# Will this change to a Trainium2 kernel pass its check?

The kernel runs 3 model parts in a row (sdxl, openelm, qwen317) on the 8 cores of one Trainium2 chip. It is written with Tile and Bass and kept as a source tree under src/, which a build step joins into one file. The check builds it, runs it in the instruction-level simulator with the race detector on, and compares the outputs with a reference. The source before the change passes.

## The change

~~~diff
--- a/src/common/mlp.py
+++ b/src/common/mlp.py
@@ -2,27 +2,25 @@
 from src.common.linear import chain
 def hidden(k, banks, hid, tokens, kts, rhs, weight, mts, act, acts, bias=None):
     nc = k.nc
-    for mt, rows in enumerate(mts):
-        cols, a, kw = slice(mt * P, mt * P + rows), acts[mt], {}
-        gate = k.bank(banks, [P, tokens])
-        chain(nc, gate[:rows, :], ((weight(0, n, cols), rhs(n)) for n in range(kts)))
+    for mt, at in enumerate(mts):
+        gate, kw = k.bank(banks, [P, tokens]), {}
+        chain(nc, gate[:], ((weight(0, n, slice(at, at + P)), rhs(n)) for n in range(kts)))
         if bias is not None:
-            kw["bias"] = bias[0][:rows, mt : mt + 1]
-        nc.scalar.activation(a[:rows, :], gate[:rows, :], act, **kw)
+            kw["bias"] = bias[0][:, mt : mt + 1]
+        nc.scalar.activation(acts[mt][:], gate[:], act, **kw)
         yield
-    for mt, rows in enumerate(mts):
-        cols, a = slice(mt * P, mt * P + rows), acts[mt]
+    for mt, at in enumerate(mts):
         up = k.bank(banks, [P, tokens])
-        chain(nc, up[:rows, :], ((weight(1, n, cols), rhs(n)) for n in range(kts)))
+        chain(nc, up[:], ((weight(1, n, slice(at, at + P)), rhs(n)) for n in range(kts)))
         if bias is None:
-            nc.vector.tensor_mul(hid[:rows, mt, :], up[:rows, :], a[:rows, :])
+            nc.vector.tensor_mul(hid[:, mt, :], up[:], acts[mt][:])
         else:
-            nc.vector.scalar_tensor_tensor(out=hid[:rows, mt, :], in0=up[:rows, :], scalar=bias[1][:rows, mt : mt + 1], in1=a[:rows, :], op0=ALU.add, op1=ALU.mult)
+            nc.vector.scalar_tensor_tensor(out=hid[:, mt, :], in0=up[:], scalar=bias[1][:, mt : mt + 1], in1=acts[mt][:], op0=ALU.add, op1=ALU.mult)
         yield
 def down(k, banks, outs, lhs, rhs, mts, cols, engines="av"):
     for c, out in enumerate(outs):
         ps = k.bank(banks, [P, cols])
-        chain(k.nc, ps[:], ((lhs(mt, rows), rhs(c, mt, rows)) for mt, rows in enumerate(mts)))
+        chain(k.nc, ps[:], ((lhs(mt), rhs(c, mt)) for mt in range(mts)))
         k.copy(engines[c % len(engines)], out, ps[:])
         yield
 def run(work):
--- a/src/openelm/config.py
+++ b/src/openelm/config.py
@@ -5,7 +5,7 @@
 KT = WIDTH // 128
 PIECE = WIDTH // 4
 HID = HIDDEN // 8
-MTS = [128, 128, 128, 64]
+MTS = [0, 128, 256, 320]
 EPS = 1e-6
 SCALE = 0.125
 MASKED = -1e30
--- a/src/openelm/ffn.py
+++ b/src/openelm/ffn.py
@@ -6,10 +6,10 @@
     hT, hid, part = k.tile("o_h2T_all"), k.tile(f"o_hid{half}"), k.tile(f"o_part{half}")
     rhs = lambda n: hT[:, :, 32 * n + 16 * half : 32 * n + 16 * half + 16]
     weight = lambda i, n, cols: k.tile(f"o_w{('gate', 'up')[i]}{n % 4 // 2}")[:, n % 2, n // 4, cols]
-    down = lambda c, mt, rows: k.tile(f"o_wdown{c // 2}")[:rows, mt, cfg.PIECE * (c % 2) : cfg.PIECE * (c % 2 + 1)]
+    down = lambda c, mt: k.tile(f"o_wdown{c // 2}")[:, mt, cfg.PIECE * (c % 2) : cfg.PIECE * (c % 2 + 1)]
     acts = [k.tile(f"o_act{n}") for n in range(4)]
     yield from mlp.hidden(k, banks, hid, P, cfg.KT, rhs, weight, cfg.MTS, ACT.Silu, acts)
-    yield from mlp.down(k, banks, [part[:, j, :] for j in range(4)], lambda mt, rows: hid[:rows, mt, :], down, cfg.MTS, cfg.PIECE)
+    yield from mlp.down(k, banks, [part[:, j, :] for j in range(4)], lambda mt: hid[:, mt, :], down, 4, cfg.PIECE)
     k.exchange.scatter(f"o_part_all{half}", part[:], "R (S q) j c -> S (j q) R c", dst=k.tile(f"o_part_all{half}")[0:64, :, :], hold=half == 0)
 def total(k, half, group):
     ps, got = k.bank(group, [P, cfg.PIECE]), k.tile(f"o_part_all{half}")
--- a/src/openelm/load.py
+++ b/src/openelm/load.py
@@ -55,6 +55,9 @@
         half_rows[16 * j + q, half, 32 * j + 16 * half + q] = 1
     table = nc.inline_tensor(half_rows.reshape(64, 2 * P), name="o_half_rows")
     nc.gpsimd.dma_start(out=k.tile("o_halves")[0:64, :, :].rearrange("p h q -> p (h q)"), in_=table[:, :])
+def pad(k):
+    for c in range(2):
+        k.nc.gpsimd.memset(k.tile(f"o_wdown{c}")[0:64, 3, :], 0.0)
 def weights(k):
     w = lambda name: k.ins[f"openelm_w_{name}"]
     whole, out = (lambda t: t[:]), {}
@@ -67,6 +70,6 @@
     for c in range(2):
         cols = slice(c * 768, (c + 1) * 768)
         out[f"o_wo{c}"] = [(whole, tiled(w("o")[:, cols]))]
-        out[f"o_wdown{c}"] = [(lambda t: t[:, 0:3, :], tiled(w("down")[0:384, cols])), (lambda t: t[0:64, 3, :], w("down")[384:448, cols])]
+        out[f"o_wdown{c}"] = [(lambda t: t[:, 0:3, :], tiled(w("down")[0:384, cols])), (lambda t: t[64:128, 3, :], w("down")[384:448, cols])]
     return out
 
--- a/src/openelm/plan.py
+++ b/src/openelm/plan.py
@@ -16,8 +16,8 @@
     *[region(f"o_wq{n}", [2, 3, 768], BF16, "s_cattn", "o_qkv") for n in range(2)],
     region("o_wkv", [2, 4, 3, 192], BF16, "s_ffn1", "o_qkv"),
     *[region(f"o_wo{c}", [6, 768], BF16, "s_ffn1", "o_wo") for c in range(2)],
-    *[region(f"o_w{n}{c}", [2, 3, 448], BF16, "o_in", "q_ffn") for n in ("gate", "up") for c in range(2)],
-    *[region(f"o_wdown{c}", [4, 768], BF16, "o_attn", "q_ffn") for c in range(2)],
+    *[region(f"o_w{n}{c}", [2, 3, 448], BF16, {"gate": "s_ffn1", "up": "o_in"}[n], "q_ffn") for n in ("gate", "up") for c in range(2)],
+    *[region(f"o_wdown{c}", [4, 768], BF16, "o_in", "q_ffn") for c in range(2)],
 ]
 WORK = [
     *[region(f"o_rms{n}_small", [8], F32, s, s) for n, s in ((1, "o_in"), (2, "o_wo"))],
--- a/src/qwen317/config.py
+++ b/src/qwen317/config.py
@@ -2,7 +2,7 @@
 HIDDEN = 6144
 KT = WIDTH // 128
 HID = HIDDEN // 8
-MTS = [128] * 6
+MTS = range(0, HID, 128)
 PIECE = WIDTH // 8
 EPS = 1e-6
 ALL = ("core_a", "core_b", "hbm")
--- a/src/qwen317/plan.py
+++ b/src/qwen317/plan.py
@@ -1,6 +1,6 @@
 from src.common.core import BF16, F32
 from src.sdxl.plan import region
-START = {"gate": ["o_attn"] * 3 + ["o_ffn0"] * 3, "up": ["o_ffn0"] * 2 + ["q_in"] * 2 + ["q_ffn", "q_in"]}
+START = {"gate": ["o_attn"] * 5 + ["o_ffn0"], "up": ["o_ffn0"] * 3 + ["q_in", "q_ffn", "q_in"]}
 REGIONS = [
     region("q_weigh", [2, 128], F32, "start", "q_in"),
     *[region(f"q_w{n}{j}", [3 if j < 5 else 1, 768], BF16, START[n][j], "q_ffn") for n in ("gate", "up") for j in range(6)],
--- a/src/schedule.py
+++ b/src/schedule.py
@@ -44,6 +44,7 @@
     small = vectors.load(k) + load.own_rows(k) + consts.late(k) + q_load.row_weights(k)
     k.later = o_load.rope_inputs(k) + o_load.mask_inputs(k) + o_load.gains(k)
     k.nc.gpsimd.tensor_copy(k.tile("s_cols32")[:], k.tile("s_cols")[:])
+    load.pad(k)
     k.stream.pump(until="s_wq")
     k.stream.small = small
     k.arena.set_banks(tr=(0, 1, 6, 7), warm=(5,))
@@ -89,7 +90,9 @@
     ffn.reduce(k, 1, y1)
 def openelm(k):
     k.exchange.open(["o_kvT_all", "o_h2T_all"], held=2)
-    at(k, "o_in")
+    k.arena.now = AT["o_in"]
+    o_load.pad(k)
+    k.stream.pump()
     k.nc.gpsimd.memset(k.tile("o_V")[:, :, :, 64:65], 1.0)
     o_inputs.run(k)
     at(k, "o_qkv")
--- a/src/sdxl/ffn.py
+++ b/src/sdxl/ffn.py
@@ -27,13 +27,13 @@
     rhs = lambda n: hT[:, :, n * 32 : (n + 1) * 32].rearrange("p r (h q) -> p h r q", h=2)
     weight = lambda i, n, cols: k.tile(f"s_w{('gate', 'up')[i]}{n % 2}")[:, n // 2, cols]
     acts = [k.tile(f"s_act{n}") for n in range(5)]
-    yield from mlp.hidden(k, banks, hid, 256, cfg.KT, rhs, weight, [P] * cfg.HT, ACT.Gelu_apprx_tanh, acts, bias)
+    yield from mlp.hidden(k, banks, hid, 256, cfg.KT, rhs, weight, range(0, cfg.HID, P), ACT.Gelu_apprx_tanh, acts, bias)
 def down(k, par, banks):
     hid, part = k.tile(f"s_hid{par}"), k.tile(f"s_part{par}")
     for half in range(2):
-        lhs = lambda mt, rows: hid[:, mt, half * P : (half + 1) * P]
-        rhs = lambda c, mt, rows: k.tile(f"s_wdown{c // 2}")[:, mt, c % 2 * 320 : c % 2 * 320 + 320]
-        yield from mlp.down(k, banks, [part[:, j, half, :] for j in range(4)], lhs, rhs, [P] * cfg.HT, cfg.QUARTER)
+        lhs = lambda mt: hid[:, mt, half * P : (half + 1) * P]
+        rhs = lambda c, mt: k.tile(f"s_wdown{c // 2}")[:, mt, c % 2 * 320 : c % 2 * 320 + 320]
+        yield from mlp.down(k, banks, [part[:, j, half, :] for j in range(4)], lhs, rhs, cfg.HT, cfg.QUARTER)
 def send_parts(k, par):
     part = k.tile(f"s_part{par}")
     k.exchange.scatter(f"s_part_all{par}", part[:].rearrange("p j h c -> p (j h) c"), "R (S q) a c -> S (a q) R c", hold=par == 1)
--- a/src/sdxl/load.py
+++ b/src/sdxl/load.py
@@ -16,13 +16,15 @@
     return ap.rearrange("(p m) n -> p m n", m=m)
 def tiled(ap):
     return ap.rearrange("(m p) n -> p m n", p=P)
+def pad(k):
+    k.nc.gpsimd.memset(k.tile("s_wo")[0:64, 2, :], 0.0)
 def weights(k):
     w = lambda name: k.ins[f"sdxl_w_{name}"]
     whole = lambda t: t[:]
     out = {f"s_w{n}": [(whole, blocked(w(n), 10))] for n in ("q", "k", "v")}
     out["s_mem"] = [(whole, k.ins["sdxl_mem"][:, :])]
     out["s_wckv"] = [(lambda t, n=n: t[:, n, :, :], blocked(w(name), 16)) for n, name in enumerate(("ck", "cv"))]
-    out["s_wo"] = [(lambda t: t[:, 0:2, :], tiled(w("o")[0:256, :])), (lambda t: t[0:64, 2, :], w("o")[256:320, :])]
+    out["s_wo"] = [(lambda t: t[:, 0:2, :], tiled(w("o")[0:256, :])), (lambda t: t[64:128, 2, :], w("o")[256:320, :])]
     for j in range(2):
         rows = slice(j * cfg.SPLIT, (j + 1) * cfg.SPLIT)
         for name in ("cq", "co", "gate", "up"):
--- a/src/sdxl/plan.py
+++ b/src/sdxl/plan.py
@@ -27,10 +27,10 @@
     region("s_mem", [2048], BF16, "start", "s_ckv"),
     region("s_wckv", [2, 16, 160], BF16, "start", "s_ckv"),
     region("s_wo", [3, 1280], BF16, "start", "s_attn"),
-    *[region(f"s_wcq{j}", [5, 1280], BF16, ("s_attn", "s_ckv")[j], "s_cq") for j in range(2)],
+    *[region(f"s_wcq{j}", [5, 1280], BF16, "s_attn", "s_cq") for j in range(2)],
     *[region(f"s_wco{j}", [5, 1280], BF16, "s_oproj", "s_co") for j in range(2)],
     *[region(f"s_w{n}{j}", [5, 640], BF16, "s_oproj", "o_wo") for n in ("gate", "up") for j in range(2)],
-    *[region(f"s_wdown{c}", [5, 640], BF16, "s_ffn1", "o_wo") for c in range(2)],
+    *[region(f"s_wdown{c}", [5, 640], BF16, "s_cq", "o_wo") for c in range(2)],
 ]
 WORK = [
     *[region(f"s_xt{t}", [1280], BF16, "start", "s_ln1") for t in range(2)],
--- a/src/sdxl/selfattn.py
+++ b/src/sdxl/selfattn.py
@@ -38,13 +38,12 @@
 def partial(k, par):
     mix, mT, op, w = k.tile("s_mix"), k.tile("s_mixT")[:, par], k.tile("s_op"), k.tile("s_wo")
     ps = k.bank("tr", [P, 3, P], BF16)
-    for kt, rows in ((0, P), (1, P), (2, 64)):
-        k.nc.tensor.transpose(ps[:rows, kt, :], mix[:, par, kt * P : kt * P + rows], k.ident[:])
-    k.nc.vector.tensor_copy(mT[:, 0:2, :], ps[:, 0:2, :])
-    k.nc.vector.tensor_copy(mT[0:64, 2, :], ps[0:64, 2, :])
+    for kt, at in enumerate((0, 128, 192)):
+        k.nc.tensor.transpose(ps[:, kt, :], mix[:, par, at : at + P], k.ident[:])
+    k.nc.vector.tensor_copy(mT, ps[:])
     for c in range(4):
         out = k.bank("mm", [P, 320])
-        chain(k.nc, out[:], ((mT[:rows, kt, :], w[:rows, kt, c * 320 : (c + 1) * 320]) for kt, rows in ((0, P), (1, P), (2, 64))))
+        chain(k.nc, out[:], ((mT[:, kt, :], w[:, kt, c * 320 : (c + 1) * 320]) for kt in range(3)))
         k.copy("av"[c % 2], op[:, c // 2, par, c % 2 * 320 : c % 2 * 320 + 320], out[:])
 def attend(k):
     ckv.prepare(k)
~~~

## Review

Nothing has been printed yet beyond the change itself, which moves region starts and replaces partial last tiles by full overlapped ones. The question here is which files make up the source tree, so that the arena, stream and schedule code can be found.

~~~text
$ wc -l src/*
    1 src/NAME
  206 src/build.py
   48 src/common/arena.py
   33 src/common/consts.py
   20 src/common/core.py
   50 src/common/exchange.py
    4 src/common/linear.py
   30 src/common/mlp.py
   39 src/common/norms.py
   23 src/common/order.py
   39 src/common/rows.py
    5 src/common/stages.py
   33 src/common/stream.py
   27 src/common/vectors.py
    8 src/main.py
   53 src/openelm/attn.py
   13 src/openelm/config.py
   22 src/openelm/ffn.py
   22 src/openelm/inputs.py
   71 src/openelm/load.py
   55 src/openelm/plan.py
   46 src/openelm/qkv.py
    9 src/qwen317/config.py
   31 src/qwen317/ffn.py
   26 src/qwen317/inputs.py
   21 src/qwen317/load.py
   20 src/qwen317/plan.py
  147 src/schedule.py
   31 src/sdxl/ckv.py
   24 src/sdxl/config.py
   51 src/sdxl/crossattn.py
   62 src/sdxl/ffn.py
   25 src/sdxl/ln1.py
   32 src/sdxl/load.py
   41 src/sdxl/oproj.py
   90 src/sdxl/plan.py
   34 src/sdxl/qkv.py
   71 src/sdxl/selfattn.py
 1563 total
~~~

The listing showed the files of src with their sizes, among them common/arena.py with 48 lines, common/stream.py and schedule.py. The question for this read is how a region gets its byte offset and how a tile waits for the earlier owner of its bytes.

~~~text
$ cat -n src/common/arena.py | sed -n '1,48p'
1	from concourse import mybir
2	from src.common.stages import ORDER
3	SBUF_BYTES = 191 * 1024
4	BANKS = 8
5	BANK_BYTES = 2048
6	SIZES = {mybir.dt.float32: 4, mybir.dt.bfloat16: 2}
7	class Region:
8	    def __init__(self, name, shape, dtype, first, last, offset=None):
9	        self.name, self.shape, self.dtype, self.first, self.last, self.offset = name, shape, dtype, first, last, offset
10	        size = SIZES[dtype]
11	        for n in shape[1:]:
12	            size *= n
13	        self.bytes = -(-size // 32) * 32
14	    def meets(self, other):
15	        return self.first <= other.last and other.first <= self.last
16	def pack(regions, capacity=SBUF_BYTES):
17	    placed = [r for r in regions if r.offset is not None]
18	    for r in sorted(regions, key=lambda r: (r.first - r.last - 1) * r.bytes):
19	        if r.offset is not None:
20	            continue
21	        busy = sorted((o.offset, o.offset + o.bytes) for o in placed if o.meets(r))
22	        at = 0
23	        for lo, hi in busy:
24	            if at + r.bytes <= lo:
25	                break
26	            at = max(at, hi)
27	        assert at + r.bytes <= capacity, f"no room for {r.name} ({r.bytes} bytes, stages {r.first} to {r.last}) at {at}"
28	        r.offset = at
29	        placed.append(r)
30	    return {r.name: r for r in regions}
31	class Arena:
32	    def __init__(self, sbuf, psum, regions):
33	        self.sbuf, self.psum, self.regions, self.now, self.serial = sbuf, psum, pack(regions), 0, 0
34	        self.banks, self.turn = {}, {}
35	    def check(self, name):
36	        r = self.regions[name]
37	        assert r.first <= self.now <= r.last, f"{name} is planned for {ORDER[r.first]} to {ORDER[r.last]}, not {ORDER[self.now]}"
38	    def tile(self, name):
39	        r = self.regions[name]
40	        return self.sbuf.tile(list(r.shape), r.dtype, name=name, offset=r.offset)
41	    def set_banks(self, **groups):
42	        self.banks, self.turn = groups, dict.fromkeys(groups, 0)
43	    def bank(self, group, shape, dtype=mybir.dt.float32):
44	        choice = self.banks[group]
45	        first = choice[self.turn[group] % len(choice)]
46	        self.turn[group] += 1
47	        self.serial += 1
48	        return self.psum.tile(list(shape), dtype, name=f"{group}_{self.serial}", offset=first * BANK_BYTES)
~~~

The arena places regions first-fit in order of size times lifespan with capacity 191*1024 bytes and asserts when one does not fit; the lines did not show waits on an earlier owner, as tile() only passes an offset to the library. The question is the order of stages and calls in schedule.py: where do the loads and banks stand?

~~~text
$ cat -n src/schedule.py | sed -n '1,80p'
1	from src.common import consts, vectors
2	from src.common.arena import Arena
3	from src.common.core import Core
4	from src.common.exchange import Exchange
5	from src.common.mlp import run
6	from src.common.order import Filler, warm
7	from src.common.stages import AT
8	from src.common.stream import Stream
9	from src.openelm import attn as o_attn
10	from src.openelm import ffn as o_ffn
11	from src.openelm import inputs as o_inputs
12	from src.openelm import load as o_load
13	from src.openelm import plan as o_plan
14	from src.openelm import qkv as o_qkv
15	from src.qwen317 import ffn as q_ffn
16	from src.qwen317 import inputs as q_inputs
17	from src.qwen317 import load as q_load
18	from src.qwen317 import plan as q_plan
19	from src.sdxl import ckv, crossattn, ffn, ln1, load, oproj, qkv, selfattn
20	from src.sdxl import config as cfg
21	from src.sdxl.plan import REGIONS
22	LOADS = [
23	    "s_wk", "s_wv", "s_wq", "s_mem", "s_wckv", "s_wo",
24	    *[f"s_w{n}{j}" for n in ("cq", "co", "gate", "up", "down") for j in range(2)],
25	    "o_wq0", "o_wq1", "o_wkv", "o_wo0", "o_wo1", *[f"o_w{n}{c}" for n in ("gate", "up", "down") for c in range(2)],
26	    *[f"q_wgate{j}" for j in range(6)], *[f"q_wup{j}" for j in (0, 1, 2, 3, 5, 4)], "q_wdown0", "q_wdown1",
27	]
28	LAST = ["s_y_all0", "o_y_all0", "o_y_all1", "q_y_all"]
29	def at(k, stage):
30	    k.arena.now = AT[stage]
31	    k.stream.pump()
32	def resume(k, stage):
33	    k.stream.gate(k.exchange.sent)
34	    at(k, stage)
35	def sdxl(k):
36	    k.pid, k.pool_pid = k.nc.sync.partition_id(), k.nc.gpsimd.partition_id()
37	    load.x_tiles(k)
38	    load.columns(k)
39	    consts.early(k, cfg.EPS)
40	    qkv.prepare(k)
41	    k.exchange.open(["s_kv_peer", "s_op_all", "s_ckv_all"], held=2)
42	    o_load.halves(k)
43	    oproj.own_rows_table(k)
44	    small = vectors.load(k) + load.own_rows(k) + consts.late(k) + q_load.row_weights(k)
45	    k.later = o_load.rope_inputs(k) + o_load.mask_inputs(k) + o_load.gains(k)
46	    k.nc.gpsimd.tensor_copy(k.tile("s_cols32")[:], k.tile("s_cols")[:])
47	    k.stream.pump(until="s_wq")
48	    k.stream.small = small
49	    k.arena.set_banks(tr=(0, 1, 6, 7), warm=(5,))
50	    at(k, "s_ln1")
51	    k.stream.flush()
52	    warm(k, 16)
53	    ln1.run(k)
54	    at(k, "s_qkv")
55	    k.arena.set_banks(tr=(0, 1), mm=(2, 3, 4, 5), acc=(6, 7), stat=(7,), row=(2, 3, 4, 5), wide_row=(2, 4), warm=(6,))
56	    qkv.run(k)
57	    resume(k, "s_attn")
58	    selfattn.attend(k)
59	    resume(k, "s_ckv")
60	    ckv.project(k)
61	    x1 = oproj.begin(k)
62	    o_load.rope(k)
63	    o_load.mask(k)
64	    warm(k, 8)
65	    at(k, "s_oproj")
66	    oproj.self_out(k, x1)
67	    k.exchange.open(["s_h3T_all1", "s_h3T_all0", "s_part_all1"], held=2)
68	    at(k, "s_cq")
69	    ffn.prepare(k)
70	    crossattn.queries(k)
71	    at(k, "s_cattn")
72	    crossattn.attend(k)
73	    at(k, "s_co")
74	    oproj.cross_out(k)
75	    at(k, "s_ln3")
76	    ffn.norm_and_gather(k)
77	    resume(k, "s_ffn1")
78	    k.arena.set_banks(tr=(0, 1), mm=(4, 5, 2, 3), wide=(6,), stat=(7,), warm=(7,))
79	    y1 = ffn.begin(k, 1, "wide")
80	    warm(k, 12)
~~~

The arena lines leave open when weights are issued after their stage opens. The question is how stream.py decides which tile to load, on which queue, and in which order the pump issues them.

~~~text
$ cat -n src/common/stream.py | sed -n '1,33p'
1	from src.common.order import after
2	def by_block(out, src):
3	    if len(src.shape) < 3 or src.ap[1][0] == src.shape[-1]:
4	        return [(out, src)]
5	    return [(out[:, m], src[:, m]) for m in range(src.shape[1])]
6	class Stream:
7	    def __init__(self, k, loads, depth=4):
8	        self.k, self.todo, self.count, self.gates, self.small = k, list(loads), 0, [], []
9	        self.sems = [k.tc.alloc_semaphore(f"stream{n}") for n in range(depth)]
10	    def gate(self, inst):
11	        self.gates = [inst.ins]
12	    def start(self, small=3):
13	        k, (name, parts) = self.k, self.todo.pop(0)
14	        tile, sem = k.tile(name), self.sems[self.count % len(self.sems)]
15	        self.count += 1
16	        pieces = [piece for part, src in parts for piece in by_block(part(tile), src)]
17	        with k.tc.tile_critical(name=f"load_{name}", done={(sem, 16 * len(pieces)): [tile]}) as section:
18	            for part, src in pieces:
19	                k.nc.sync.dma_start(out=part, in_=src).then_inc(sem, 16)
20	        for inst in self.gates:
21	            after(k.tc, section, inst, "the stream pauses for an exchange")
22	        for _ in range(min(small, len(self.small))):
23	            self.small.pop(0)()
24	    def flush(self):
25	        while self.small:
26	            self.small.pop(0)()
27	    def pump(self, until=None):
28	        k = self.k
29	        while self.todo and k.arena.regions[self.todo[0][0]].first <= k.arena.now:
30	            name = self.todo[0][0]
31	            self.start()
32	            if name == until:
33	                break
~~~

The pump of stream.py issues LOADS strictly in list order and stops at the first region whose stage is not open; all loads use nc.sync and one of four semaphores. The arena compares stages as integers, and its assertion looks up their names in ORDER, imported from common/stages.py. The question is the order of the stages, needed for each lifespan in the packing.

~~~text
$ cat -n src/common/stages.py | sed -n '1,5p'
1	ORDER = [
2	    "start", "s_ln1", "s_qkv", "s_attn", "s_ckv", "s_oproj", "s_cq", "s_cattn", "s_co", "s_ln3", "s_ffn1",
3	    "s_red1", "o_in", "o_qkv", "o_kv", "o_attn", "o_wo", "o_ffn0", "o_red0", "q_in", "q_ffn", "q_out", "end",
4	]
5	AT = {name: n for n, name in enumerate(ORDER)}
~~~

The arena shows that placement depends on every region, so the list of all sdxl regions is needed. The question is what lies in SBUF in the sdxl plan, with which size and which stages.

~~~text
$ cat -n src/sdxl/plan.py | sed -n '1,80p'
1	from src.common.arena import Region
2	from src.common.core import BF16, F32, P
3	from src.common.stages import AT
4	def region(name, shape, dtype, first, last):
5	    return Region(name, [P, *shape], dtype, AT[first], AT[last])
6	CONSTANTS = [
7	    region("ident", [128], BF16, "start", "end"),
8	    region("zeros", [512], BF16, "start", "end"),
9	    region("minus_half", [1], F32, "start", "end"),
10	    region("ones", [128], BF16, "start", "q_in"),
11	    region("ones32", [128], F32, "start", "s_ln3"),
12	    region("eps_row", [2], F32, "start", "s_ln3"),
13	    region("regroup", [64], BF16, "start", "s_oproj"),
14	    region("vector_rows", [128], BF16, "start", "s_ckv"),
15	    region("vectors", [66], F32, "s_attn", "q_in"),
16	    region("bias_rows", [3, 1280], BF16, "start", "q_in"),
17	    region("group_sums", [2, 128], F32, "start", "end"),
18	    region("spread", [4, 128], F32, "start", "q_in"),
19	]
20	SMALL = [
21	    region("s_cols", [2, 10], BF16, "start", "s_qkv"),
22	    region("s_cols32", [2, 10], F32, "start", "s_qkv"),
23	    region("s_xown", [1280], BF16, "start", "s_oproj"),
24	]
25	WEIGHTS = [
26	    *[region(f"s_w{n}", [10, 320], BF16, "start", "s_qkv") for n in "qkv"],
27	    region("s_mem", [2048], BF16, "start", "s_ckv"),
28	    region("s_wckv", [2, 16, 160], BF16, "start", "s_ckv"),
29	    region("s_wo", [3, 1280], BF16, "start", "s_attn"),
30	    *[region(f"s_wcq{j}", [5, 1280], BF16, ("s_attn", "s_ckv")[j], "s_cq") for j in range(2)],
31	    *[region(f"s_wco{j}", [5, 1280], BF16, "s_oproj", "s_co") for j in range(2)],
32	    *[region(f"s_w{n}{j}", [5, 640], BF16, "s_oproj", "o_wo") for n in ("gate", "up") for j in range(2)],
33	    *[region(f"s_wdown{c}", [5, 640], BF16, "s_ffn1", "o_wo") for c in range(2)],
34	]
35	WORK = [
36	    *[region(f"s_xt{t}", [1280], BF16, "start", "s_ln1") for t in range(2)],
37	    *[region(f"s_xn{t}", [1280], BF16, "s_ln1", "s_ln1") for t in range(2)],
38	    *[region(f"s_ln1_small{t}", [32], F32, "s_ln1", "s_ln1") for t in range(2)],
39	    region("s_hT", [10, 256], BF16, "s_ln1", "s_qkv"),
40	    region("s_QT", [3, 256], BF16, "s_qkv", "s_attn"),
41	    region("s_kv", [1418], BF16, "start", "s_attn"),
42	    region("s_kv_peer", [1418], BF16, "start", "s_attn"),
43	    *[region(f"s_P{n}", [512], BF16, "s_attn", "s_attn") for n in range(4)],
44	    *[region(f"s_PT{n}", [4, 128], BF16, "s_attn", "s_attn") for n in range(4)],
45	    region("s_nmax", [10], F32, "s_attn", "s_attn"),
46	    region("s_rec", [10], F32, "s_attn", "s_attn"),
47	    region("s_mix", [2, 320], BF16, "s_attn", "s_attn"),
48	    region("s_mixT", [2, 3, 128], BF16, "s_attn", "s_attn"),
49	    region("s_op", [2, 2, 640], BF16, "s_attn", "s_oproj"),
50	    region("s_op_all", [8, 640], BF16, "start", "s_oproj"),
51	    region("s_own_rows", [2, 128], BF16, "start", "s_oproj"),
52	    region("s_memT", [16, 128], BF16, "s_attn", "s_ckv"),
53	    region("s_ckv", [2, 160], BF16, "s_ckv", "s_cq"),
54	    region("s_ckv_all", [8, 2, 160], BF16, "start", "s_cattn"),
55	    *[region(f"s_c{n}", [1280], BF16, "s_cq", "s_cq") for n in "kv"],
56	    region("s_kcT", [10, 128], BF16, "s_cq", "s_cattn"),
57	    region("s_Vc", [20, 65], BF16, "s_cq", "s_cattn"),
58	    *[region(f"s_x{n}", [640], F32, a, b) for n, a, b in ((1, "s_oproj", "s_co"), (2, "s_co", "q_in"))],
59	    region("s_ln2_small", [32], F32, "s_oproj", "s_oproj"),
60	    region("s_h2", [640], BF16, "s_oproj", "s_oproj"),
61	    region("s_h2T", [5, 128], BF16, "s_oproj", "s_cq"),
62	    region("s_qc", [640], BF16, "s_cq", "s_cq"),
63	    region("s_qcT", [5, 128], BF16, "s_cq", "s_cattn"),
64	    region("s_cmax", [10], F32, "s_cattn", "s_cattn"),
65	    region("s_crec", [10], F32, "s_cattn", "s_cattn"),
66	    region("s_Pc", [10, 128], BF16, "s_cattn", "s_cattn"),
67	    region("s_PcT", [10, 128], BF16, "s_cattn", "s_cattn"),
68	    region("s_mixc", [640], BF16, "s_cattn", "s_cattn"),
69	    region("s_mixcT", [5, 128], BF16, "s_cattn", "s_co"),
70	    region("s_ln2_t", [5, 128], F32, "s_oproj", "s_oproj"),
71	    region("s_ln3_t", [10, 32], F32, "s_ln3", "s_ln3"),
72	    region("s_gb_m", [2, 10], F32, "s_cq", "s_ln3"),
73	    region("s_ln3_small", [32], F32, "s_ln3", "s_ln3"),
74	    region("s_h3", [640], BF16, "s_ln3", "s_ln3"),
75	    *[region(f"s_h3T{par}", [10, 32], BF16, "s_ln3", "s_red1") for par in range(2)],
76	    region("s_h3T_all1", [8, 320], BF16, "s_oproj", "s_ffn1"),
77	    region("s_h3T_all0", [8, 320], BF16, "s_oproj", "o_wo"),
78	    *[region(f"s_act{n}", [256], BF16, "s_ffn1", "o_wo") for n in range(5)],
79	    region("s_hid1", [5, 256], BF16, "s_ffn1", "s_ffn1"),
80	    region("s_hid0", [5, 256], BF16, "s_red1", "o_wo"),
~~~

The sdxl plan gave the sizes and stages, but stopped at line 80 and lists s_hid0 last. The question is which regions lines 81 to 90 still add.

~~~text
$ cat -n src/sdxl/plan.py | sed -n '80,90p'
80	    region("s_hid0", [5, 256], BF16, "s_red1", "o_wo"),
81	    region("s_part1", [4, 2, 320], BF16, "s_ffn1", "o_qkv"),
82	    region("s_part_all1", [8, 320], BF16, "s_oproj", "s_red1"),
83	    region("s_part0", [4, 2, 320], BF16, "s_red1", "o_red0"),
84	    region("s_part_all0", [8, 320], BF16, "o_ffn0", "q_in"),
85	    region("s_y1", [320], BF16, "s_red1", "o_red0"),
86	    region("s_y_all1", [8, 320], BF16, "o_attn", "q_out"),
87	    region("s_y0", [320], BF16, "q_in", "end"),
88	    region("s_y_all0", [8, 320], BF16, "o_ffn0", "end"),
89	]
90	REGIONS = CONSTANTS + SMALL + WEIGHTS + WORK
~~~

The change opens o_wgate at s_ffn1 and o_wdown at o_in, and the arena lines show that the bytes depend on the whole plan. The question is which regions openelm/plan.py lists, with sizes and stages.

~~~text
$ cat -n src/openelm/plan.py | sed -n '1,55p'
1	from src.common.core import BF16, F32
2	from src.sdxl.plan import region
3	SMALL = [
4	    region("o_cs_in", [64], BF16, "start", "s_oproj"),
5	    region("o_cs32", [64], F32, "s_ckv", "s_oproj"),
6	    region("o_g_in", [2, 64], BF16, "start", "s_oproj"),
7	    region("o_rope", [2, 4, 64], F32, "s_ckv", "o_qkv"),
8	    region("o_qtok", [1], F32, "start", "s_oproj"),
9	    region("o_ktok", [256], F32, "start", "s_oproj"),
10	    region("o_mask", [256], BF16, "s_ckv", "o_attn"),
11	    region("o_row_g_a", [384], BF16, "start", "o_in"),
12	    region("o_row_g_m", [384], BF16, "start", "o_wo"),
13	    region("o_halves", [2, 128], BF16, "start", "q_ffn"),
14	]
15	WEIGHTS = [
16	    *[region(f"o_wq{n}", [2, 3, 768], BF16, "s_cattn", "o_qkv") for n in range(2)],
17	    region("o_wkv", [2, 4, 3, 192], BF16, "s_ffn1", "o_qkv"),
18	    *[region(f"o_wo{c}", [6, 768], BF16, "s_ffn1", "o_wo") for c in range(2)],
19	    *[region(f"o_w{n}{c}", [2, 3, 448], BF16, "o_in", "q_ffn") for n in ("gate", "up") for c in range(2)],
20	    *[region(f"o_wdown{c}", [4, 768], BF16, "o_attn", "q_ffn") for c in range(2)],
21	]
22	WORK = [
23	    *[region(f"o_rms{n}_small", [8], F32, s, s) for n, s in ((1, "o_in"), (2, "o_wo"))],
24	    *[region(f"o_rms{n}_sq", [384], BF16, s, s) for n, s in ((1, "o_in"), (2, "o_wo"))],
25	    region("o_h1", [384], BF16, "o_in", "o_in"),
26	    region("o_h1T", [3, 128], BF16, "o_in", "o_qkv"),
27	    region("o_sq", [4, 64], F32, "o_qkv", "o_qkv"),
28	    region("o_qk_small", [16], F32, "o_qkv", "o_qkv"),
29	    *[region(f"o_{n}", [4, 64], F32, "o_qkv", "o_qkv") for n in ("xr", "t1", "t2")],
30	    region("o_qkv", [5, 64], BF16, "o_qkv", "o_kv"),
31	    region("o_QT", [12, 32], BF16, "o_kv", "o_attn"),
32	    region("o_kvT", [128], BF16, "o_kv", "o_wo"),
33	    region("o_kvT_all", [8, 96], BF16, "s_red1", "o_attn"),
34	    region("o_vT", [3, 256], BF16, "o_attn", "o_attn"),
35	    region("o_V", [2, 3, 65], BF16, "o_in", "o_attn"),
36	    *[region(f"o_p{n}", [256], BF16, "o_attn", "o_attn") for n in range(3)],
37	    region("o_small", [8], F32, "o_kv", "o_attn"),
38	    region("o_pT", [6, 128], BF16, "o_attn", "o_attn"),
39	    region("o_mix", [3, 64], BF16, "o_attn", "o_wo"),
40	    region("o_mixT", [6, 32], BF16, "o_wo", "o_wo"),
41	    region("o_h2", [384], BF16, "o_wo", "o_wo"),
42	    region("o_h2T", [3, 128], BF16, "o_wo", "o_red0"),
43	    region("o_x1", [384], F32, "o_wo", "q_ffn"),
44	    region("o_h2T_all", [8, 384], BF16, "s_red1", "q_ffn"),
45	    *[region(f"o_act{n}", [128], BF16, "o_ffn0", "q_ffn") for n in range(4)],
46	    region("o_hid0", [4, 128], BF16, "o_ffn0", "o_ffn0"),
47	    region("o_hid1", [4, 128], BF16, "o_ffn0", "q_ffn"),
48	    region("o_part0", [4, 384], BF16, "o_ffn0", "o_red0"),
49	    region("o_part1", [4, 384], BF16, "o_ffn0", "q_out"),
50	    *[region(f"o_part_all{h}", [8, 384], BF16, "o_ffn0", "q_ffn") for h in range(2)],
51	    region("o_y0", [384], BF16, "o_red0", "q_out"),
52	    region("o_y1", [384], BF16, "q_ffn", "end"),
53	    *[region(f"o_y_all{h}", [8, 384], BF16, "o_ffn0", "end") for h in range(2)],
54	]
55	REGIONS = SMALL + WEIGHTS + WORK
~~~

The change moves the starts of q_wgate and q_wup as well. The question is which regions qwen317/plan.py lists, with sizes and stages.

~~~text
$ cat -n src/qwen317/plan.py | sed -n '1,20p'
1	from src.common.core import BF16, F32
2	from src.sdxl.plan import region
3	START = {"gate": ["o_attn"] * 3 + ["o_ffn0"] * 3, "up": ["o_ffn0"] * 2 + ["q_in"] * 2 + ["q_ffn", "q_in"]}
4	REGIONS = [
5	    region("q_weigh", [2, 128], F32, "start", "q_in"),
6	    *[region(f"q_w{n}{j}", [3 if j < 5 else 1, 768], BF16, START[n][j], "q_ffn") for n in ("gate", "up") for j in range(6)],
7	    *[region(f"q_wdown{c}", [6, 1024], BF16, "q_ffn", "q_ffn") for c in range(2)],
8	    region("q_rms_small", [8], F32, "q_in", "q_in"),
9	    region("q_rms_sq", [384], BF16, "q_in", "q_in"),
10	    region("q_h", [384], BF16, "q_in", "q_in"),
11	    region("q_hT", [16, 16], BF16, "q_in", "q_ffn"),
12	    region("q_hT_all", [8, 256], BF16, "o_ffn0", "q_ffn"),
13	    region("q_x", [256], BF16, "q_in", "q_out"),
14	    *[region(f"q_act{n}", [128], BF16, "q_ffn", "q_ffn") for n in range(6)],
15	    region("q_hid", [6, 128], BF16, "q_ffn", "q_ffn"),
16	    region("q_part", [4, 512], BF16, "q_ffn", "end"),
17	    region("q_part_all", [8, 256], BF16, "q_in", "q_out"),
18	    region("q_y", [256], BF16, "q_out", "end"),
19	    region("q_y_all", [8, 256], BF16, "o_ffn0", "end"),
20	]
~~~

The plans show every region. One hazard is that regions placed anew may not fit or may share bytes. The question is where docs describe tile_critical, done semaphores and the release of a pool slot by offset.

~~~text
$ grep -rnE 'tile_critical|tc\.collective|block_collective|acquire_for_writing|offset=|shared_outs' docs
(library or docs, not printed)
~~~

The docs search pointed, among other places, to 02-tile.md from line 48 on. The question is what waits a tile with offset gets against earlier tiles on its bytes.

~~~text
$ cat -n docs/trainium-docs/programming-models/02-tile.md | sed -n '46,100p'
(library or docs, not printed)
~~~

02-tile.md says of tiles placed by offset that Tile adds a wait: the first write to a tile comes after the last use of those tiles that were written before it on the same bytes; whether a non-overlapping second writer also waits was not shown. The change leaves qwen317/ffn.py alone while the way mlp.down takes mts and calls lhs and rhs, and the form of MTS, change. The question is whether qwen calls mlp.down with a two-argument rows function, or slices weights per tile in a way the new offsets break.

~~~text
$ cat -n src/qwen317/ffn.py | sed -n '1,31p'
1	from src.common import mlp
2	from src.common.core import ACT, P
3	from src.common.linear import chain
4	from src.qwen317 import config as cfg
5	def weight(k, which, n, cols):
6	    j, m = (n % 4, n // 4) if n < 12 else (4, n - 12) if n < 15 else (5, 0)
7	    return k.tile(f"q_w{('gate', 'up')[which]}{j}")[:, m, cols]
8	def run(k, meanwhile):
9	    hT, hid, part = k.tile("q_hT_all"), k.tile("q_hid"), k.tile("q_part")
10	    rhs = lambda n: hT[:, :, 16 * n : 16 * n + 16]
11	    acts = [k.tile(f"q_act{n}") for n in range(6)]
12	    work = mlp.hidden(k, "mm", hid, P, cfg.KT, rhs, lambda i, n, cols: weight(k, i, n, cols), cfg.MTS, ACT.Silu, acts)
13	    meanwhile()
14	    mlp.run(work)
15	    ps = [k.bank("mm", [P, 512]) for _ in range(4)]
16	    for c in range(4):
17	        chain(k.nc, ps[c][:], ((hid[:, mt, :], k.tile(f"q_wdown{c // 2}")[:, mt, c % 2 * 512 : c % 2 * 512 + 512]) for mt in range(6)))
18	        k.copy("av"[c % 2], part[:, c, :], ps[c][:])
19	    src = part[:].rearrange("p c n -> p (c n)").rearrange("p (j n) -> p j n", n=cfg.PIECE)
20	    k.exchange.scatter("q_part_all", src, "R (S q) j c -> S (j q) R c")
21	def finish(k):
22	    nc, got, y = k.nc, k.tile("q_part_all"), k.tile("q_y")
23	    ps = k.bank("wide", [P, cfg.PIECE])
24	    chain(nc, ps[:], ((k.ident[:], got[:, r, :]) for r in range(8)))
25	    nc.vector.tensor_add(y[:], ps[:], k.tile("q_x")[:])
26	    k.exchange.to_first("q_y_all", y[:])
27	def store(k):
28	    every, rows = k.tile("q_y_all"), k.outs[2].rearrange("(s q) n -> q s n", s=8)
29	    for j in range(8):
30	        engine = (k.nc.sync, k.nc.scalar, k.nc.gpsimd)[j % 3]
31	        engine.dma_start(out=rows[:, :, j * cfg.PIECE : (j + 1) * cfg.PIECE], in_=every[16 * j : 16 * j + 16, :, :])
~~~

qwen317/ffn.py calls mlp.hidden and mlp.run but not mlp.down, and slices with the offset given, while sdxl and openelm have both mlp.down callers changed. The sentence of 02-tile.md on this wait of tiles with offsets speaks of the first write, and o_wdown now has two writers, a gpsimd memset and sync loads on other bytes. Does the changed kernel pass the check?

## Verdict

1. The change opens weights earlier and makes the last tiles of the openelm feed-forward and of s_mix full and overlapping, with zeros in rows 0:64 of the last chunk of s_wo and o_wdown.
2. Values: hidden rows 64:128 of tile 3 are columns 384 to 447 and meet w_down rows 384:448; the repeated rows meet zeros. s_mix columns 192:320 pair likewise. Qwen's ffn.py calls mlp.hidden (line 12) and mlp.run (line 14), not mlp.down; closed.
3. Memory: arena.py 16-30 worked by hand puts q_wdown1 at 165888 to 178176; smallest regions were not all placed, so a fit is likely.
4. Reuse: o_wdown1 takes 111104 to 117248, after s_wco1 and s_part_all1 (113664 to 118784). The latter's last stage is s_red1, and ffn.reduce at schedule.py 89 stands before pad; by 02-tile.md the first write of a tile with an offset comes after the last use of those tiles that were written before it on the same bytes. Whether the loads beside the memset wait by themselves was not shown, but o_wup0 (117248 to 122624) also meets s_part_all1 and stands ahead on nc.sync; likely closed.
5. Deadlock: LOADS is monotone after the change, and pad follows exchange.open.
6. The heaviest risk is 4, which likely comes out safe.

Forecast: passes.

## The check

~~~text
tile_stack_sdxl_openelm_qwen317.py: 36 modules, 1399 lines
Relative error of output 0 in the simulator: 5.029e-03
Relative error of output 1 in the simulator: 6.229e-03
Relative error of output 2 in the simulator: 7.345e-03
1 passed
~~~

## What the pass rests on

The check passed with relative errors of 5.029e-03, 6.229e-03 and 7.345e-03, so the answer to the last question is yes. The full last tile makes openelm/ffn.py multiply by all 128 rows of chunk 3 of o_wdown, of which the loads fill rows 64 to 127. How should the check fail when the call that zeroes rows 0 to 63 is taken away?

The memset called as o_load.pad(k) in openelm of schedule.py is the writer that the change adds for rows 0:64 of chunk 3 of o_wdown0 and o_wdown1; the two parts of each load cover chunks 0 to 2 and rows 64:128 of chunk 3. It keeps the doubled hidden columns 320 to 383 out of the sum. Without it the first down product of openelm/ffn.py for mt 3 should read bytes last written through earlier tiles on the same offsets, or never written, and the check should stop with a bad read.

~~~diff
--- a/src/schedule.py
+++ b/src/schedule.py
@@ -91,7 +91,6 @@
 def openelm(k):
     k.exchange.open(["o_kvT_all", "o_h2T_all"], held=2)
     k.arena.now = AT["o_in"]
-    o_load.pad(k)
     k.stream.pump()
     k.nc.gpsimd.memset(k.tile("o_V")[:, :, :, 64:65], 1.0)
     o_inputs.run(k)
~~~

Bad read likely: the run should stop at the matmul of mlp.down in the openelm feed-forward, reading o_wdown0 rows 0:64 of chunk 3, with a message of potentially conflicting or uninitialized bytes, not a race or deadlock.

~~~text
tile_stack_sdxl_openelm_qwen317.py: 36 modules, 1398 lines
E   concourse.bass_interp.WorkerFailure: Worker process crashed during simulation: 1 (exit code 1), 2 (exit code 1), 3 (exit code 1), 4 (exit code 1), 5 (exit code 1), 6 (exit code 1), 7 (exit code 1), 8 (exit code 1)
E   Worker 1 raised RuntimeError: Attempt to read data for sbuf tensor o_wdown0_1618 (id: 123) accessed memory that's potentially conflicting with
E     - s_wco1_876 (debug: Some(OpDebugInfo(OpDebugInfoData { op_name: None, tensorizer_id: None, filename: Some("tile_stack_sdxl_openelm_qwen317.py"), lineno: Some(98), bass_funcname: Some("common_arena__Arena.tile"), kernel_name: Some("test_tile_stack_sdxl_openelm_qwen317:timed_kernel"), 
E    [len(self.mem_ids) = 200]
E   caused by RuntimeError: in instruction I-2392: OpDebugInfo(OpDebugInfoData { op_name: None, tensorizer_id: None, filename: Some("tile_stack_sdxl_openelm_qwen317.py"), lineno: Some(183), bass_funcname: Some("common_linear__chain"), kernel_name: Some("test_tile_stack_sdxl_openelm_qwen317:timed_kernel"), 
E   (The other workers' errors are in this exception's `raised`, and on stderr.)
1 failed
~~~

## Why

In src/openelm/config.py the last hidden tile becomes columns 320 to 447, and src/openelm/ffn.py stops cutting o_wdown by rows, so mlp.down multiplies by all 128 rows of chunk 3. The load in src/openelm/load.py fills rows 64:128 of that chunk with w_down rows 384:448, and pad writes zeros to rows 0:64, which meet the repeated columns 320 to 383. With pad the check passed; without the call o_load.pad(k) all eight workers raised, and worker 1 reported a read of o_wdown0 potentially conflicting with s_wco1. The runs do not isolate the memset of s_wo, the earlier region starts, or the place of pad ahead of the pump. In these runs the down products held where each row of o_wdown they read had been written through that tile, and failed where rows 0:64 of chunk 3 lacked such a write.

Read before the verdict: src/common/arena.py:1-48, src/schedule.py:1-80, src/common/stream.py:1-33, src/common/stages.py:1-5, src/sdxl/plan.py:1-80, src/sdxl/plan.py:80-90, src/openelm/plan.py:1-55, src/qwen317/plan.py:1-20, docs/trainium-docs/programming-models/02-tile.md:46-100, src/qwen317/ffn.py:1-31.
